# Will this change to a Trainium2 kernel pass its check?

The kernel runs 3 model parts in a row (electra, cnx2, lstm) on the 8 cores of one Trainium2 chip. It is written with Tile and Bass and kept as a source tree under src/, which a build step joins into one file. The check builds it, runs it in the instruction-level simulator with the race detector on, and compares the outputs with a reference. The source before the change passes.

## The change

~~~diff
--- a/src/cnx2/down.py
+++ b/src/cnx2/down.py
@@ -6,6 +6,7 @@
 def run(k, b, port, loads):
     nc, w, hid, ys = k.nc, k.sb(f"c{b}_wdown"), k.sb(f"c{b}_hid"), k.sb(f"c{b}_ys")
     lo = HALO if b == 0 else 0
+    loads(k.stream.gate(behind=hid[:, 0, :1]))
     banks = [k.ps(t, [P, T], F32, "down") for t in range(CT)]
     with section(k, f"down{b}") as s:
         for t, ps in enumerate(banks):
@@ -27,7 +28,6 @@
         s.finished("pe", w, hid)
         s.finished("act", *banks[1::2], ys)
         s.finished("dve", *banks[::2], COLS[b].tile(k), ys)
-    loads(k.stream.gate())
     port.scatter(ys[:].rearrange("p s t c -> p s (t c)"), "R p S c -> S p R c")
 def prepare(k):
     ys = k.sb("c0_ys")
--- a/src/cnx2/grn.py
+++ b/src/cnx2/grn.py
@@ -1,19 +1,8 @@
 from src.common.matmul import group
 from src.common.types import ALU, AXIS, CORES, F32, P
 from src.common.warm import spin
-from src.cnx2.config import EPS, FF, FM
+from src.cnx2.config import FF, FM
 from src.cnx2.plan import COLS
-def run(k, b, port):
-    nc, g = k.nc, k.sb(f"c{b}_grn")
-    size, one, ones = g[:, 1, :], k.sb(f"c{b}_sum1"), k.sb("ones_f")
-    ps = k.ps(6, [P, 1], F32, "size")
-    for m in range(FM):
-        nc.gpsimd.tensor_tensor(size[:, m : m + 1], g[:, 0, m : m + 1], k.sb("half")[:], ALU.pow)
-        if m == FM - 1:
-            spin(k, 7, 5)
-        group(k, ps[:1, :], [(ones[:, :1], size[:, m : m + 1])], start=m == 0, stop=m == FM - 1)
-    nc.vector.tensor_scalar_add(one[:], ps[:1, :], EPS * FF / CORES)
-    port.gather(one[:], "R o c -> S o R c")
 def scale(k, b):
     nc, g, hid, sums, ones = k.nc, k.sb(f"c{b}_grn"), k.sb(f"c{b}_hid"), k.sb(f"c{b}_sums"), k.sb("ones_f")
     size, factor, small = g[:, 1, :], g[:, 2, :], g[:, 3, :]
--- a/src/cnx2/up.py
+++ b/src/cnx2/up.py
@@ -1,25 +1,40 @@
 from src.common.matmul import group
 from src.common.section import section
-from src.common.types import ACT, ALU, F32, P
-from src.cnx2.config import CT, FM, T
+from src.common.types import ACT, ALU, BANK_F32, CORES, F32, P
+from src.common.warm import turn_over
+from src.cnx2.config import CT, EPS, FF, FM, T
 from src.cnx2.plan import COLS
-def run(k, b, loads):
+def run(k, b, port, loads):
     nc, w, h, hid, g, sq = k.nc, *(k.sb(f"c{b}_{x}") for x in ("wup", "hTa", "hid", "grn", "sq"))
-    banks = [k.ps(3 + m, [P, T], F32, "up") for m in range(FM)]
+    half, ones = k.sb("half"), k.sb("ones_f")
+    loads(k.stream.gate(behind=h[:, 0, 0, :1]))
+    banks, total = [k.ps(3 + m, [P, T], F32, "up") for m in range(FM)], k.ps(6, [P, 1], F32, "size")
+    def size(m):
+        s.wait(nc.tensor, "pool", m + 1)
+        return group(k, total[:1, :], [(ones[:, :1], g[:, 1, m : m + 1])], start=m == 0, stop=m == FM - 1)
     with section(k, f"up{b}") as s:
         for m, ps in enumerate(banks):
             last = group(k, ps[:, :], [(w[:, t, m * P : (m + 1) * P], h[:, :, t, :]) for t in range(CT)])
             s.wait(nc.scalar, "pe", s.done(last, "pe"))
             gelu = nc.scalar.activation(hid[:, m, :], ps[:, :], ACT.Gelu_apprx_tanh, bias=COLS[b].col(k, "b_up", m))
             s.wait(nc.vector, "act", s.done(gelu, "act"))
-            if m:
-                s.wait(nc.vector, "dve", m)
+            s.wait(nc.vector, "dve", m)
             square = nc.vector.scalar_tensor_tensor(
                 sq[:], hid[:, m, :], 1.0, hid[:, m, :], ALU.mult, ALU.mult, accum_out=g[:, 0, m : m + 1]
             )
-            s.done(square, "dve")
-        s.finished("pe", w, h)
+            s.wait(nc.gpsimd, "dve", s.done(square, "dve"))
+            s.done(nc.gpsimd.tensor_tensor(g[:, 1, m : m + 1], g[:, 0, m : m + 1], half[:], ALU.pow), "pool")
+        rest = k.ps(7, [P, BANK_F32], F32, "spin")
+        for m in range(FM):
+            if m == FM - 1:
+                turn_over(k, rest, 5)
+            last = size(m)
+        s.done(last, "pe")
+        s.finished("pe", w, h, total, rest, ones, k.sb("zeros"))
         s.finished("act", *banks, COLS[b].tile(k))
-        s.finished("dve", hid, sq, g)
-    loads(k.stream.gate())
+        s.finished("dve", hid, sq)
+        s.finished("pool", g, half)
+    one = k.sb(f"c{b}_sum1")
+    nc.vector.tensor_scalar_add(one[:], total[:1, :], EPS * FF / CORES)
+    port.gather(one[:], "R o c -> S o R c")
 
--- a/src/common/stream.py
+++ b/src/common/stream.py
@@ -1,11 +1,15 @@
 from src.common.order import after
+from src.common.types import F32
 RING = 16
 class Stream:
     def __init__(self, k):
         self.k, self.count = k, 0
         self.ring = [k.tc.alloc_semaphore(f"stream_{i}") for i in range(RING)]
-    def gate(self):
-        return self.k.nc.tensor.nop()
+    def gate(self, behind=None):
+        if behind is None:
+            return self.k.nc.tensor.nop()
+        ps = self.k.ps(7, [1, 1], F32, "probe")
+        return self.k.nc.tensor.matmul(ps[:, :], behind, behind, start=True, stop=True)
     def load(self, tile, pairs, queue="sp", gate=None):
         sem = self.ring[self.count % RING]
         self.count += 1
--- a/src/common/warm.py
+++ b/src/common/warm.py
@@ -1,6 +1,8 @@
 from src.common.types import BANK_F32, F32, P
-def spin(k, bank, count, cols=BANK_F32):
-    z, ps = k.sb("zeros"), k.ps(bank, [P, BANK_F32], F32, "spin")
+def turn_over(k, ps, count):
+    z = k.sb("zeros")
     for i in range(count):
-        k.nc.tensor.matmul(ps[:, :cols], z[:, :P], z[:, :cols], start=i == 0, stop=i == count - 1)
+        k.nc.tensor.matmul(ps[:, :], z[:, :P], z[:, :], start=i == 0, stop=i == count - 1)
+def spin(k, bank, count):
+    turn_over(k, k.ps(bank, [P, BANK_F32], F32, "spin"), count)
 
--- a/src/lstm/cell.py
+++ b/src/lstm/cell.py
@@ -1,19 +1,22 @@
+from src.common.section import section
 from src.common.types import ACT, ALU, BF16, P
 from src.lstm.config import CU
-def update(k, step, ps):
+def update(k, step, ps, ahead):
     nc, i = k.nc, step % 2
-    s, t, c, hb = k.sb(f"l_s{i}"), k.sb(f"l_t{i}"), k.sb("l_c"), k.sb(f"l_hb{i}")
-    nc.scalar.activation(s[:], ps[:], ACT.Sigmoid)
-    nc.vector.scalar_tensor_tensor(t[:, 0, :], s[:, 2, :], -0.5, s[:, 0, :], ALU.add, ALU.mult)
-    nc.vector.tensor_mul(t[:, 1, :], s[:, 1, :], c[:])
-    nc.vector.tensor_add(c[:], t[:, 0, :], t[:, 1, :])
-    nc.scalar.activation(t[:, 2, :], c[:], ACT.Tanh, scale=2.0)
-    nc.vector.tensor_mul(hb[:], s[:, 3, :], t[:, 2, :])
-    return hb
-def turn(k, step, hb):
-    i = step % 2
-    ps, hs = k.ps(2, [P, P], BF16, "hT"), k.sb(f"l_hs{i}")
-    k.nc.tensor.transpose(ps[:CU, :], hb[:, :], k.sb("ident")[:, :])
-    k.nc.vector.tensor_copy(hs[:], ps[:CU, :])
+    s, t, c, hb, hs = k.sb(f"l_s{i}"), k.sb(f"l_t{i}"), k.sb("l_c"), k.sb(f"l_hb{i}"), k.sb(f"l_hs{i}")
+    ps_t, ident, v = k.ps(2, [P, P], BF16, "hT"), k.sb("ident"), nc.vector
+    ahead()
+    with section(k, "cell") as x:
+        x.wait(v, "act", x.done(nc.scalar.activation(s[:], ps[:], ACT.Sigmoid), "act"))
+        x.done(v.scalar_tensor_tensor(t[:, 0, :], s[:, 2, :], -0.5, s[:, 0, :], ALU.add, ALU.mult), "dve")
+        x.wait(v, "dve", x.done(v.tensor_mul(t[:, 1, :], s[:, 1, :], c[:]), "dve"))
+        x.wait(nc.scalar, "dve", x.done(v.tensor_add(c[:], t[:, 0, :], t[:, 1, :]), "dve"))
+        x.wait(v, "act", x.done(nc.scalar.activation(t[:, 2, :], c[:], ACT.Tanh, scale=2.0), "act"))
+        x.wait(nc.tensor, "dve", x.done(v.tensor_mul(hb[:], s[:, 3, :], t[:, 2, :]), "dve"))
+        x.wait(v, "pe", x.done(nc.tensor.transpose(ps_t[:CU, :], hb[:, :], ident[:, :]), "pe"))
+        x.done(v.tensor_copy(hs[:], ps_t[:CU, :]), "dve")
+        x.finished("act", ps)
+        x.finished("dve", s, t, c, hb, hs, ps_t)
+        x.finished("pe", ident)
     return hs
 
--- a/src/lstm/plan.py
+++ b/src/lstm/plan.py
@@ -24,8 +24,8 @@
 def of(k, c, name):
     return k.sb(f"l{c % SETS}_{name}")
 SPANS = [
-    *[Span(f"l_win{t}", (P, GATES, HS), BF16, "c0_conv", "l_recur") for t in range(KT)],
-    *[Span(f"l_wback{r}", (P, GATES, HS), BF16, "c0_down", "l_recur") for r in range(KR)],
+    *[Span(f"l_win{t}", (P, GATES, HS), BF16, "e_ffn", "l_recur") for t in range(KT)],
+    *[Span(f"l_wback{r}", (P, GATES, HS), BF16, "c0_up", "l_recur") for r in range(KR)],
     Span("l_bin", (1, GATES, HS), BF16, "c0_conv", "l_recur"),
     Span("l_h0", (B, H), BF16, "c0_conv", "l_begin"),
     Span("l_c0", (P, HS), BF16, "c0_conv", "l_begin"),
@@ -42,8 +42,8 @@
     *[Span(f"l_hs{i}", (CU, P), BF16, "l_begin", "l_recur") for i in range(2)],
     Span("l_wo", (P, KR, HS), BF16, "c0_conv", "l_out"),
     Span("l_brow", (1, HS + H), BF16, "c0_conv", "l_out"),
-    *[Span(f"l_wmup{t}", (P, 3, FS), BF16, "l_recur", "l_out") for t in range(HT // 3)],
-    *[Span(f"l_wmdown{m}", (P, H), BF16, "l_recur", "l_out") for m in range(FM)],
+    *[Span(f"l_wmup{t}", (P, 3, FS), BF16, "c1_conv", "l_out") for t in range(HT // 3)],
+    *[Span(f"l_wmdown{m}", (P, H), BF16, "c1_up", "l_out") for m in range(FM)],
     Span("l_pick", (ROWS, Q), BF16, "begin", "l_out"),
     Span("l_y", (ROWS, PARTS, H), BF16, "begin", "l_out"),
     *COLS.spans,
--- a/src/lstm/recur.py
+++ b/src/lstm/recur.py
@@ -1,4 +1,4 @@
-from src.lstm.cell import turn, update
+from src.lstm.cell import update
 from src.lstm.config import B, CH, CU, STEPS
 from src.lstm.gates import Gates
 AHEAD = 6
@@ -7,22 +7,20 @@
     gates = Gates(k, 0, lambda t: got[:, 0, t, :B])
     gates.state(stop=False)
     return gates
-def run(k, now, load, between):
+def run(k, now, between):
     h, x = k.sb("l_h"), k.sb("l_xT")
     for step in range(STEPS):
         slot = h[:, step + 1].rearrange("p (a j) b -> p a (j b)", j=CH)
         with k.exchange.open(slot, stream="state") as port:
             now.state() if step else now.inputs(stop=True)
-            load(step)
-            hb = update(k, step, now.ps)
-            now = None
+            then = None
             if step + 1 < STEPS:
                 rows = slice((step + 1) * B, (step + 2) * B)
-                now = Gates(k, step + 1, lambda t, rows=rows: x[:, t, rows])
-                now.inputs(AHEAD)
-            hs = turn(k, step, hb)
+                then = Gates(k, step + 1, lambda t, rows=rows: x[:, t, rows])
+            hs = update(k, step, now.ps, lambda: then and then.inputs(AHEAD))
             port.gather(hs[:], "R (p a) c -> S (R p) a c", a=CU // 16)
-            if now:
-                now.inputs()
+            if then:
+                then.inputs()
+            now = then
         between(step)
 
--- a/src/lstm/tail.py
+++ b/src/lstm/tail.py
@@ -39,12 +39,6 @@
         elif step == 11:
             self.open_proj(2)
             norm.turned(k, 1)
-    def load(self, step):
-        k = self.k
-        if step < 4:
-            plan.load_up(k, k.stream.gate(), step)
-        elif step < 7:
-            plan.load_down(k, k.stream.gate(), step - 4)
     def rest(self):
         k = self.k
         with norm.open_turn(k, 1) as port:
@@ -59,7 +53,6 @@
         mlp.partial(k, 1, (1, 2))
         with mlp.open_down(k, 1) as port:
             mlp.scatter(k, 1, port)
-        output.rows(k, 1)
         opened, src = output.open_send(k, range(1), "out0", behind=plan.of(k, 2, "nTa")[:1, 0, 0, :1])
         with opened as send:
             send([src])
@@ -68,6 +61,7 @@
             mlp.partial(k, 2)
             mlp.scatter(k, 2, port)
         output.store(k, 0)
+        output.rows(k, 1)
         banks = output.open_rows(k, 2)
         opened, src = output.open_send(k, range(1, 3), "out1")
         with opened as send:
--- a/src/schedule.py
+++ b/src/schedule.py
@@ -41,6 +41,7 @@
     gate = k.stream.gate()
     for b in range(2):
         c_plan.load_weights(k, b, gate)
+    l_plan.load_input(k, gate, range(6))
     y = ffn.ffn(k)
     taps.build(k, 0)
     taps.bias(k, 0)
@@ -49,15 +50,15 @@
     conv.take(k)
 LOADS = {
     "begin": (
-        lambda k, g: l_plan.load_input(k, g, range(5)),
-        lambda k, g: l_plan.load_offset(k, g),
+        lambda k, g: l_plan.load_input(k, g, range(6, 12)),
+        lambda k, g: [l_plan.load_offset(k, g), *(l_plan.load_up(k, g, i) for i in range(4))],
     ),
     "up": (
-        lambda k, g: l_plan.load_input(k, g, range(5, 12)),
-        lambda k, g: l_plan.load_state(k, g, range(4, 12)),
+        lambda k, g: l_plan.load_state(k, g, range(8)),
+        lambda k, g: [l_plan.load_down(k, g, m) for m in range(3)],
     ),
     "down": (
-        lambda k, g: l_plan.load_state(k, g, range(4)),
+        lambda k, g: l_plan.load_state(k, g, range(8, 12)),
         lambda k, g: [l_plan.load_small(k, g), l_plan.load_proj(k, g)],
     ),
 }
@@ -80,14 +81,12 @@
     spin(k, 7, 11)
     with ex(k.sb(f"c{b}_sums")[:]) as port:
         k.stage(f"c{b}_up")
-        up.run(k, b, loads["up"])
-        if b == 0:
-            begin.count(k)
-        else:
-            e_output.store(k)
-        grn.run(k, b, port)
+        up.run(k, b, port, loads["up"])
     if b:
         begin.select(k)
+        e_output.store(k)
+    else:
+        begin.count(k)
     spin(k, 7, 5)
     with ex(k.sb(f"c{b}_yr")[:]) as port:
         k.stage(f"c{b}_down")
@@ -118,7 +117,7 @@
     spin(k, 6, 5)
     begin.take_input(k)
     tail = Tail(k)
-    recur.run(k, gates, tail.load, tail.between)
+    recur.run(k, gates, tail.between)
     k.stage("l_out")
     tail.rest()
 def run(k):
~~~

## Review

The diff moves lstm/cell.py and the size sums of cnx2/up.py into section(k, ...), with s.wait, s.done and s.finished. The question is where section is defined, and which other callers use its waits and counts.

~~~text
$ grep -rnE 'section\(|def (wait|done|finished)|import section|class Section' src
src/electra/ffn.py:2:from src.common.section import section
src/electra/ffn.py:20:    with section(k, "ffn") as s:
src/cnx2/down.py:2:from src.common.section import section
src/cnx2/down.py:10:    with section(k, f"down{b}") as s:
src/cnx2/up.py:2:from src.common.section import section
src/cnx2/up.py:9:    with section(k, f"up{b}") as s:
src/common/section.py:9:class Section:
src/common/section.py:20:    def done(self, inst, flag):
src/common/section.py:22:    def wait(self, engine, flag, count):
src/common/section.py:27:    def finished(self, flag, *tiles):
src/common/section.py:31:def section(k, name):
~~~

The grep gave src/common/section.py lines 9 to 31 for the class and its methods, with callers in electra/ffn.py, cnx2/down.py and cnx2/up.py. Which semaphores do done and wait use, how do counts start over, and what are the finished tiles released behind?

~~~text
$ cat -n src/common/section.py | sed -n '1,60p'
1	from contextlib import contextmanager
2	class Flag:
3	    def __init__(self, k, name):
4	        self.sem, self.count = k.tc.alloc_semaphore(name), 0
5	    def raise_by(self, inst):
6	        inst.then_inc(self.sem, 1)
7	        self.count += 1
8	        return self.count
9	class Section:
10	    def __init__(self, k, name):
11	        self.k, self.name, self.flags, self.tiles, self.seen = k, name, {}, {}, {}
12	    def flag(self, name):
13	        if name not in self.flags:
14	            pool = self.k.flags
15	            if name not in pool:
16	                pool[name] = Flag(self.k, f"flag_{name}")
17	            pool[name].count = 0
18	            self.flags[name], self.tiles[name] = pool[name], []
19	        return self.flags[name]
20	    def done(self, inst, flag):
21	        return self.flag(flag).raise_by(inst)
22	    def wait(self, engine, flag, count):
23	        key = (id(engine), flag)
24	        if count > self.seen.get(key, 0):
25	            self.seen[key] = count
26	            engine.wait_ge(self.flag(flag).sem, count)
27	    def finished(self, flag, *tiles):
28	        self.flag(flag)
29	        self.tiles[flag] += [t[:] for t in tiles]
30	@contextmanager
31	def section(k, name):
32	    s, done = Section(k, name), {}
33	    with k.tc.tile_critical(name=name, done=done):
34	        yield s
35	        for flag, tiles in s.tiles.items():
36	            done[(s.flags[flag].sem, s.flags[flag].count)] = tiles
~~~

section.py lines 12-36 pool one semaphore per flag name, set the Python count to 0 on first use in a section, and give final counts with tiles to tile_critical. The question is where tile_critical is defined.

~~~text
$ grep -rnE tile_critical lib/concourse
(library or docs, not printed)
~~~

section.py did not show a clearing of the pooled semaphores. Which pages under docs describe tile_critical, its done map and semaphore clears?

~~~text
$ grep -rnE 'tile_critical|sem_clear|done=' docs
(library or docs, not printed)
~~~

The library grep gave the stub at line 849 of tile_rust.pyi; the docs grep gave 02-tile.md lines 118-173, which say that done values count from entry and that Tile adds no waits between the instructions of the body. Which obligations does a done section carry: entry waits, reuse of a semaphore, unlisted tiles, waits within one engine?

~~~text
$ cat -n docs/trainium-docs/programming-models/02-tile.md | sed -n '116,176p'
(library or docs, not printed)
~~~

02-tile.md lines 147-172 showed that a listed semaphore's count at entry is added to the body's own wait_ge, and that listed tiles have to be finished at their listed value. In the diff k.sb places the tiles: how does src/common/arena.py, if present, place Spans and free them between stages?

~~~text
$ cat -n src/common/arena.py | sed -n '1,70p'
1	from dataclasses import dataclass
2	import concourse.bass as bass
3	from src.common.stages import ORDER, STAGES
4	from src.common.types import BANK, size_of
5	ALIGN = 64
6	LIMIT = 207 * 1024
7	@dataclass(frozen=True)
8	class Span:
9	    name: str
10	    shape: tuple
11	    dtype: object
12	    born: str
13	    dies: str
14	    @property
15	    def bytes(self):
16	        n = size_of(self.dtype)
17	        for d in self.shape[1:]:
18	            n *= d
19	        return -(-n // ALIGN) * ALIGN
20	    def meets(self, other):
21	        return ORDER[self.born] <= ORDER[other.dies] and ORDER[other.born] <= ORDER[self.dies]
22	def place(spans):
23	    placed, at = [], {}
24	    for s in sorted(spans, key=lambda s: (-s.bytes, ORDER[s.born], s.name)):
25	        assert s.name not in at, s.name
26	        taken = sorted((at[t.name], at[t.name] + t.bytes) for t in placed if s.meets(t))
27	        off = 0
28	        for lo, hi in taken:
29	            if off + s.bytes <= lo:
30	                break
31	            off = max(off, hi)
32	        at[s.name] = off
33	        placed.append(s)
34	    return at
35	class Arena:
36	    def __init__(self, tc, stack, spans):
37	        self.spans = {s.name: s for s in spans}
38	        self.at = place(spans)
39	        self.top = max(self.at[s.name] + s.bytes for s in spans)
40	        assert self.top <= LIMIT, f"the plan needs {self.top} bytes of {LIMIT}"
41	        self.sbuf = stack.enter_context(tc.tile_pool(name="arena", bufs=1))
42	        self.psum = stack.enter_context(tc.tile_pool(name="banks", bufs=1, space=bass.MemoryType.PSUM))
43	        self.tiles, self.count, self.now = {}, 0, 0
44	    def stage(self, name):
45	        assert ORDER[name] >= self.now, name
46	        self.now = ORDER[name]
47	    def __call__(self, name):
48	        s = self.spans[name]
49	        assert ORDER[s.born] <= self.now <= ORDER[s.dies], f"{name} is not in use in stage {STAGES[self.now]}"
50	        if name not in self.tiles:
51	            self.tiles[name] = self.sbuf.tile(list(s.shape), s.dtype, name=name, offset=self.at[name])
52	        return self.tiles[name]
53	    def bank(self, first, shape, dtype, name):
54	        self.count += 1
55	        return self.psum.tile(list(shape), dtype, name=f"{name}_{self.count}", offset=first * BANK)
~~~

arena.py lines 20-40 place spans largest first where stages meet, assert a limit of 207*1024 bytes, and line 49 asserts that a tile is used inside its stages. The diff moves births to e_ffn, c0_up, c1_conv and c1_up. Which spans and stages does the whole of src declare?

~~~text
$ grep -rnE 'Span\(|STAGES =|ORDER =|^ +"[a-z0-9_]+",( "|$)' src
src/electra/plan.py:9:    *[Span(f"e_x{t}", (P, D), BF16, "begin", "e_qkv") for t in range(NT)],
src/electra/plan.py:10:    Span("e_xT", (P, KT, T), BF16, "e_qkv", "e_attn"),
src/electra/plan.py:11:    Span("e_wqk", (P, KT, 2 * E), BF16, "begin", "e_qkv"),
src/electra/plan.py:12:    Span("e_wv", (P, KT, E), BF16, "begin", "e_attn"),
src/electra/plan.py:13:    Span("e_brow", (1, 3 * E), BF16, "begin", "e_attn"),
src/electra/plan.py:14:    Span("e_qT", (E, T), BF16, "e_qkv", "e_attn"),
src/electra/plan.py:15:    Span("e_kT", (E, T), BF16, "e_qkv", "e_attn"),
src/electra/plan.py:16:    Span("e_v", (P, NT, E), BF16, "e_qkv", "e_attn"),
src/electra/plan.py:17:    *[Span(f"e_p{i}", (P, T), BF16, "e_attn", "e_attn") for i in range(NT)],
src/electra/plan.py:18:    *[Span(f"e_pT{i}", (P, NT, P), BF16, "e_attn", "e_attn") for i in range(2)],
src/electra/plan.py:19:    Span("e_soft", (P, NT, 4), F32, "e_attn", "e_attn"),
src/electra/plan.py:20:    Span("e_oT", (E, T + HALO), BF16, "begin", "e_attn"),
src/electra/plan.py:21:    Span("e_mix", (E, CORES, NR), BF16, "e_attn", "e_proj"),
src/electra/plan.py:22:    Span("e_mixT", (P, KT, NR), BF16, "e_attn", "e_proj"),
src/electra/plan.py:23:    Span("e_res", (NR, D), BF16, "begin", "e_proj"),
src/electra/plan.py:24:    Span("e_wo", (P, KT, D), BF16, "begin", "e_proj"),
src/electra/plan.py:25:    Span("e_orow", (1, 2 * D), BF16, "begin", "e_ffn"),
src/electra/plan.py:26:    Span("e_n", (NR, D), BF16, "e_proj", "e_out"),
src/electra/plan.py:27:    Span("e_x1T", (P, KT, NR), BF16, "e_proj", "e_ffn"),
src/electra/plan.py:28:    *[Span(f"e_wup{q}", (P, KT, FF // PIECES), BF16, "begin", "e_ffn") for q in range(PIECES)],
src/electra/plan.py:29:    *[Span(f"e_wdown{q}", (P, FT // PIECES, D), BF16, "begin", "e_ffn") for q in range(PIECES)],
src/electra/plan.py:30:    Span("e_hid", (P, FT, NR), BF16, "e_ffn", "e_ffn"),
src/electra/plan.py:31:    Span("e_st", (P, 2, 6), F32, "e_proj", "e_out"),
src/electra/plan.py:32:    Span("e_mv", (P, 4), F32, "e_proj", "e_out"),
src/electra/plan.py:33:    Span("e_yT", (P, KT, NR), BF16, "e_out", "c0_conv"),
src/electra/plan.py:34:    Span("e_y", (NR, CORES, D), BF16, "begin", "l_recur"),
src/cnx2/plan.py:15:        Span(c + "wup", (P, CT, FS), BF16, "begin", c + "up"),
src/cnx2/plan.py:16:        Span(c + "wdown", (P, FM, D), BF16, "begin", c + "down"),
src/cnx2/plan.py:17:        Span(c + "diag", (P, CT, TAPS, P), BF16, "begin", c + "conv"),
src/cnx2/plan.py:18:        Span(c + "bl", (P, CT), F32, "begin", c + "sum"),
src/cnx2/plan.py:19:        *([Span(c + "x", (P, CT, WIDE), BF16, "c0_sum", c + "conv")] if b else []),
src/cnx2/plan.py:20:        Span(c + "res", (P, CT, cols), F32, "e_out" if b == 0 else "c0_sum", c + "sum"),
src/cnx2/plan.py:21:        Span(c + "n", (OWN, D), BF16, c + "conv", c + "conv"),
src/cnx2/plan.py:22:        Span(c + "hT", (P, CT, OWN), BF16, c + "conv", c + "up"),
src/cnx2/plan.py:23:        Span(c + "hTa", (P, CORES, CT, OWN), BF16, "e_ffn" if b == 0 else "c0_down", c + "up"),
src/cnx2/plan.py:24:        Span(c + "hid", (P, FM, T), BF16, c + "up", c + "down"),
src/cnx2/plan.py:25:        Span(c + "sq", (P, T), BF16, c + "up", c + "up"),
src/cnx2/plan.py:26:        Span(c + "grn", (P, 4, FM), F32, c + "up", c + "down"),
src/cnx2/plan.py:27:        Span(c + "sum1", (1, 1), F32, c + "up", c + "down"),
src/cnx2/plan.py:28:        Span(c + "sums", (1, CORES, 1), F32, c + "conv", c + "down"),
(94 lines in all)
~~~

The grep printed the electra spans and the cnx2 spans up to plan.py line 28, such as c0_hid from c0_up to c0_down and e_wdown until e_ffn, but stopped before the lstm spans and the stage list. In the diff src/schedule.py holds the loads: at which stage and after which engine work does each moved load now stand?

~~~text
$ cat -n src/schedule.py | sed -n '28,107p'
28	    qkv.project(k)
29	    k.stage("e_attn")
30	    with k.exchange.open(k.sb("e_mixT")[:]) as port:
31	        attention.attend(k)
32	        port.scatter(k.sb("e_mix")[:], "R (p a) S c -> S (R p) a c", a=4)
33	    k.nc.scalar.preload_act_table(ACT.Gelu_apprx_tanh)
34	    k.stage("e_proj")
35	    e_plan.COLS.build(k, 6)
36	    ps = proj.open_sums(k)
37	    c_plan.COLS[0].build(k, 7)
38	    spin(k, 5, 12)
39	    proj.project(k, ps)
40	    k.stage("e_ffn")
41	    gate = k.stream.gate()
42	    for b in range(2):
43	        c_plan.load_weights(k, b, gate)
44	    y = ffn.ffn(k)
45	    taps.build(k, 0)
46	    taps.bias(k, 0)
47	    k.stage("e_out")
48	    ffn.finish(k, y)
49	    conv.take(k)
50	LOADS = {
51	    "begin": (
52	        lambda k, g: l_plan.load_input(k, g, range(5)),
53	        lambda k, g: l_plan.load_offset(k, g),
54	    ),
55	    "up": (
56	        lambda k, g: l_plan.load_input(k, g, range(5, 12)),
57	        lambda k, g: l_plan.load_state(k, g, range(4, 12)),
58	    ),
59	    "down": (
60	        lambda k, g: l_plan.load_state(k, g, range(4)),
61	        lambda k, g: [l_plan.load_small(k, g), l_plan.load_proj(k, g)],
62	    ),
63	}
64	def block(k, b):
65	    ex, loads = k.exchange.open, {name: lambda g, f=f: f[b](k, g) for name, f in LOADS.items()}
66	    with ex(k.sb(f"c{b}_hTa")[:]) as port:
67	        k.stage(f"c{b}_conv")
68	        loads["begin"](k.stream.gate())
69	        if b == 0:
70	            down.prepare(k)
71	        conv.run(k, b, port)
72	    if b == 0:
73	        c_plan.COLS[1].build(k, 6)
74	        e_output.rows(k)
75	        conv.residual(k)
76	        taps.bias(k, 1)
77	        taps.build(k, 1, range(4))
78	    if b:
79	        l_output.clear(k)
80	    spin(k, 7, 11)
81	    with ex(k.sb(f"c{b}_sums")[:]) as port:
82	        k.stage(f"c{b}_up")
83	        up.run(k, b, loads["up"])
84	        if b == 0:
85	            begin.count(k)
86	        else:
87	            e_output.store(k)
88	        grn.run(k, b, port)
89	    if b:
90	        begin.select(k)
91	    spin(k, 7, 5)
92	    with ex(k.sb(f"c{b}_yr")[:]) as port:
93	        k.stage(f"c{b}_down")
94	        grn.scale(k, b)
95	        down.run(k, b, port, loads["down"])
96	    if b == 0:
97	        taps.build(k, 1, range(4, 6))
98	    else:
99	        begin.double_gate(k, [f"l_win{t}" for t in range(12)])
100	    spin(k, 7, 13)
101	def cnx2(k):
102	    block(k, 0)
103	    k.stage("c0_sum")
104	    e_output.send(k, k.sb("c0_yr")[:1, 0, :1])
105	    total.first(k)
106	    block(k, 1)
107	    with k.exchange.open(k.sb("l_xg")[:]) as port:
~~~

schedule.py lines 41-49 put the ffn gate ahead of c_plan.load_weights at e_ffn, and lines 82-95 call up.run and down.run after their k.stage. What do the stream loads do with their ring and gate?

~~~text
$ grep -rnE . src/common/stream.py
1:from src.common.order import after
2:RING = 16
3:class Stream:
4:    def __init__(self, k):
5:        self.k, self.count = k, 0
6:        self.ring = [k.tc.alloc_semaphore(f"stream_{i}") for i in range(RING)]
7:    def gate(self):
8:        return self.k.nc.tensor.nop()
9:    def load(self, tile, pairs, queue="sp", gate=None):
10:        sem = self.ring[self.count % RING]
11:        self.count += 1
12:        engine = {"sp": self.k.nc.sync, "act": self.k.nc.scalar}[queue]
13:        with self.k.tc.tile_critical(name="load", done={(sem, 16 * len(pairs)): [tile[:]]}) as section:
14:            for out, in_ in pairs:
15:                engine.dma_start(out=out, in_=in_).then_inc(sem, 16)
16:        if gate:
17:            after(self.k, section, gate, "loads run between exchanges")
~~~

stream.py lines 9-17 list each load's exact count and tile in its own tile_critical with done, so by 02-tile.md line 157 an increment on a reused ring semaphore waits for the prior count. The diff also moves output.rows(k, 1) in lstm/tail.py: which banks do the lstm files open?

~~~text
$ grep -rnE '\.ps\(|def (rows|open_rows|store|open_send|partial|scatter|open_down|rest|open_proj|between|load_[a-z]+|run|state|inputs)|\.load\(|^[A-Z_]+ = |^[A-Z]+, |self\.ps|proj\[|bank' src/lstm
src/lstm/gates.py:6:        self.ps = k.ps(step % 2, [P, GATES, CU], F32, "gates")
src/lstm/gates.py:12:            out = self.ps[B * j : B * (j + 1), :, :]
src/lstm/gates.py:15:    def inputs(self, count=None, stop=False):
src/lstm/gates.py:20:    def state(self, stop=True):
src/lstm/recur.py:4:AHEAD = 6
src/lstm/recur.py:10:def run(k, now, load, between):
src/lstm/proj.py:7:        self.ps = k.ps(3, [P, HS], F32, "z")
src/lstm/proj.py:10:            out = self.ps[B * t : B * (t + 1), :]
src/lstm/proj.py:12:    def inputs(self):
src/lstm/proj.py:17:    def states(self):
src/lstm/config.py:2:STEPS = 12
src/lstm/config.py:3:B = 32
src/lstm/config.py:4:T = STEPS * B
src/lstm/config.py:5:H = 1536
src/lstm/config.py:6:IN = 768
src/lstm/config.py:7:KT = 2 * IN // P
src/lstm/config.py:8:CT = IN // P
src/lstm/config.py:9:HS = H // CORES
src/lstm/config.py:10:KR = H // P
src/lstm/config.py:11:HT = H // P
src/lstm/config.py:12:GATES = 4
src/lstm/config.py:13:CH = 4
src/lstm/config.py:14:CU = HS // CH
src/lstm/config.py:15:FF = 3072
src/lstm/config.py:16:FS = FF // CORES
src/lstm/config.py:17:FM = FS // P
src/lstm/config.py:18:EPS = 1e-5
src/lstm/config.py:19:POS = 48
src/lstm/config.py:20:PART = 4
src/lstm/config.py:21:PARTS = STEPS // PART
src/lstm/config.py:22:ROWS = PART * B
src/lstm/config.py:23:Q = ROWS // CORES
src/lstm/config.py:24:ZP = HS // 2
src/lstm/config.py:25:ZW = ZP + 6
src/lstm/config.py:26:NW = 2 * HS
src/lstm/config.py:27:NN = H // NW
src/lstm/output.py:6:def open_rows(k, c):
src/lstm/output.py:7:    zr, banks = of(k, c, "zr"), []
src/lstm/output.py:9:        ps = k.ps((4, 5, 6, 7)[n], [P, NW], F32, "last")
src/lstm/output.py:14:        banks.append(ps)
(76 lines in all)
~~~

The grep printed output.py lines 6, 7, 9 and 14, with banks 4 to 7 for rows opened by open_rows, and gates.py line 6 with bank step % 2, distinct from bank 2 in the cell. Does output.rows touch PSUM banks that open_rows would reuse after the move, and which tiles does output.store read?

~~~text
$ cat -n src/lstm/output.py | sed -n '1,75p'
1	from src.common.clear import clear as clear_slots
2	from src.common.matmul import copy, group
3	from src.common.types import BF16, F32, P
4	from src.lstm.config import HS, NN, NW, Q, ROWS, ZP
5	from src.lstm.plan import of
6	def open_rows(k, c):
7	    zr, banks = of(k, c, "zr"), []
8	    for n in range(NN):
9	        ps = k.ps((4, 5, 6, 7)[n], [P, NW], F32, "last")
10	        bias = k.sb("l_brow")[:, HS + n * NW : HS + (n + 1) * NW]
11	        group(k, ps[:Q, :], [(k.sb("ones")[:1, :Q], bias)], stop=False)
12	        z = zr[:, 2 * n : 2 * n + 2, :ZP].bitcast(BF16)
13	        group(k, ps[:Q, :].rearrange("p (r n) -> p r n", n=HS), [(k.sb("ident")[:Q, :Q], z)], start=False, stop=False)
14	        banks.append(ps)
15	    return banks
16	def close_rows(k, c, banks):
17	    y, out = of(k, c, "yr"), k.sb("l_y")
18	    for n, ps in enumerate(banks):
19	        cols = slice(n * NW, (n + 1) * NW)
20	        group(k, ps[:Q, :], [(k.sb("l_pick")[:], y[:, cols])], start=False)
21	        copy(k, out[:Q, c, cols], ps[:Q, :], act=n % 2)
22	def rows(k, c):
23	    close_rows(k, c, open_rows(k, c))
24	def clear(k):
25	    clear_slots(k, k.sb("l_y")[:])
26	def open_send(k, parts, stream, behind=None):
27	    y = k.sb("l_y")[:, parts.start : parts.stop, :]
28	    return k.exchange.open_rank0([(y, lambda r: y[r * Q : (r + 1) * Q])], stream, behind), y[:Q]
29	def store(k, c):
30	    k.nc.sync.dma_start(out=k.outs[2][c * ROWS : (c + 1) * ROWS, :], in_=k.sb("l_y")[:, c, :])
~~~

output.py lines 22-23 open and close their own banks, so the moved rows call holds none across mlp; store(k, 0) reads l_y of part 0. In up.py g is finished at the pool count although PE reads g[:, 1] later. Does anything write size before the sums arrive, does any spin pass cols, what is the width of zeros, and how are stages ordered?

~~~text
$ grep -rnE '\bsize\b|\bfactor\b|\bcols=|"zeros"|STAGES|ORDER =|"c0_down", "c0_sum"|^    "c1_up"|sums\[' src
src/cnx2/grn.py:8:    size, one, ones = g[:, 1, :], k.sb(f"c{b}_sum1"), k.sb("ones_f")
src/cnx2/grn.py:9:    ps = k.ps(6, [P, 1], F32, "size")
src/cnx2/grn.py:11:        nc.gpsimd.tensor_tensor(size[:, m : m + 1], g[:, 0, m : m + 1], k.sb("half")[:], ALU.pow)
src/cnx2/grn.py:14:        group(k, ps[:1, :], [(ones[:, :1], size[:, m : m + 1])], start=m == 0, stop=m == FM - 1)
src/cnx2/grn.py:19:    size, factor, small = g[:, 1, :], g[:, 2, :], g[:, 3, :]
src/cnx2/grn.py:20:    nc.vector.scalar_tensor_tensor(factor, size, float(FF), COLS[b].cols(k, "grn"), ALU.mult, ALU.mult)
src/cnx2/grn.py:22:    group(k, tot[:, :], [(ones[:1, :], sums[:].rearrange("o r c -> o (r c)"))])
src/cnx2/grn.py:26:    nc.vector.tensor_scalar(factor, factor, small[:, 1:2], 1.0, ALU.mult, ALU.add)
src/cnx2/grn.py:28:        nc.vector.tensor_scalar_mul(hid[:, m, :], hid[:, m, :], factor[:, m : m + 1])
src/common/stages.py:1:STAGES = (
src/common/stages.py:4:    "c0_conv", "c0_up", "c0_down", "c0_sum",
src/common/stages.py:8:ORDER = {name: i for i, name in enumerate(STAGES)}
src/common/stages.py:9:LAST = STAGES[-1]
src/common/clear.py:2:    zeros = k.sb("zeros")[: slots.shape[0], :256]
src/common/warm.py:2:def spin(k, bank, count, cols=BANK_F32):
src/common/warm.py:3:    z, ps = k.sb("zeros"), k.ps(bank, [P, BANK_F32], F32, "spin")
src/common/arena.py:3:from src.common.stages import ORDER, STAGES
src/common/arena.py:49:        assert ORDER[s.born] <= self.now <= ORDER[s.dies], f"{name} is not in use in stage {STAGES[self.now]}"
src/common/consts.py:6:    Span("zeros", (P, 512), BF16, "begin", LAST),
src/common/consts.py:16:    v.memset(k.sb("zeros")[:], 0.0)
src/lstm/tail.py:8:        self.sums[c] = proj.open_part(self.k, c)
~~~

The grep shows scale writing factor at grn.py lines 20 and 26 and only reading size; zeros is 512 columns; no call with cols= was printed, though spin may be called positionally. Lines 4 and 8 of stages.py keep c0_up before c0_down. The total of the arena, stages.py lines 5-7, and exchange sources were not read and stay open. Does the changed kernel pass?

## Verdict

1. The change puts the size sums and the cell into sections with done counts, starts loads earlier and gates some behind a matmul.
2. Pooled flags: section.py 12-36 resets only the Python count; 02-tile.md 157 adds the entry count to body waits and orders increments across sections. No semaphore race follows. The same rule covers the ring in stream.py 9-15.
3. Cell: DVE waits act 1, dve 2, act 2, pe 1; ACT waits dve 3; PE waits dve 4. Each cross-engine read has its wait, and the final dve 5 covers the listed tiles. Gates use banks 0 and 1 (gates.py 6), the transpose bank 2.
4. up.py: PE, ACT, DVE, GpSimd, PE is a forward chain without a cycle. The tile g is finished at pool FM although PE reads g[:, 1] later. That weighs most. grn.py 19-28 writes g[:, 2] and g[:, 3] and reads g[:, 1], so no overwrite was found there. The next owner of those bytes likely follows the sums exchange.
5. Spans: moved loads stand at or after their new births (arena.py 49, schedule.py 40-95). Pool tiles on reused bytes are likely ordered by Tile.
6. output.rows(k, 1) opens and closes its own banks (output.py 22-23).
7. Open: the arena total against 207*1024 and the exchange code, weighed as unlikely to fail. The result is likely a pass.

Forecast: passes.

## The check

~~~text
tile_stack_electra_cnx2_lstm.py: 45 modules, 1409 lines
Relative error of output 0 in the simulator: 4.383e-03
Relative error of output 1 in the simulator: 5.747e-03
Relative error of output 2 in the simulator: 6.816e-03
1 passed
~~~

## What the pass rests on

The check passed with three outputs within tolerance, but a pass does not show which order carries it. The diff has a PE wait in size(m) of cnx2/up.py, between GpSimd's pow into g[:, 1] and the sum that reads it. Does the check fail without this wait, and with which message?

In cnx2/up.py, size(m) makes PE wait for pool m + 1 before the matmul reads g[:, 1, m]. GpSimd writes that column with pow inside the same section. By 02-tile.md line 118, Tile adds no waits between the instructions of the body, so this wait is what replaced the order that Tile gave to the old grn.run. The up matmuls run ahead of the pow through the waits of ACT, DVE and GpSimd, but neither they nor PE's place in its queue put the pow ahead of the sum. Without the wait, the write on GpSimd and the read on PE should be a data race, or an unwritten column should be read if PE gets there first.

~~~diff
--- a/src/cnx2/up.py
+++ b/src/cnx2/up.py
@@ -10,7 +10,6 @@
     loads(k.stream.gate(behind=h[:, 0, 0, :1]))
     banks, total = [k.ps(3 + m, [P, T], F32, "up") for m in range(FM)], k.ps(6, [P, 1], F32, "size")
     def size(m):
-        s.wait(nc.tensor, "pool", m + 1)
         return group(k, total[:1, :], [(ones[:, :1], g[:, 1, m : m + 1])], start=m == 0, stop=m == FM - 1)
     with section(k, f"up{b}") as s:
         for m, ps in enumerate(banks):
~~~

The build should succeed and the simulator run should fail. The likely message is a data race from the race detector between the GpSimd pow and the PE size matmul on c0_grn; an uninitialized read of that tile is the less likely form.

~~~text
tile_stack_electra_cnx2_lstm.py: 45 modules, 1408 lines
E   concourse.bass_interp.WorkerRaceCondition: Worker process crashed during simulation: 1 (exit code 1), 2 (exit code 1), 3 (exit code 1), 4 (exit code 1), 5 (exit code 1), 6 (exit code 1), 7 (exit code 1), 8 (exit code 1)
E   Worker 1 raised bass_rust.RaceCondition: Single-core race (core 0)
E   READ(c0_grn_970) without proper synchronization with prior op WRITE(c0_grn_970) which is Pool instruction #25, but this READ is only synchronized with Pool instructions through #19.
E   Prior Instruction I-1031 :  PL TensorTensor wait:S[flag_dve]>=1 out=[dt.float32@c0_grn_970_set+3:[[12, 128], [1, 1]]] in=[dt.float32@c0_grn_970_set:[[12, 128], [1, 1]], dt.float32@half_158_set:[[1, 128], [1, 1]]] op=AluOpType.pow  update:S[flag_pool]++1 layer=timed_kernel
E   Current Instruction I-1059 :  PE Matmult wait:S[Activation_88]>=29 out=[dt.float32@size_63_1017_set:[[1, 1], [1, 1]]] in=[dt.float32@c0_grn_970_set+3:[[12, 128], [1, 1]], dt.float32@ones_f_154_set:[[128, 128], [1, 1]]] start_tensor_calc=True stop_tensor_calc=False tile_size=(128, 32) tile_position=(0, 0)  layer=timed_kernel
E   Prior WRITE AP: PhysicalAccessPattern(ap=[[12, 128], [1, 1]], offset=3, dtype=dt.float32, dynamic_ap_info=None, memref='c0_grn_970', memsetref='c0_grn_970_set', shape_register=None, bass_ap=None)
E   Current READ AP: PhysicalAccessPattern(ap=[[12, 128], [1, 1]], offset=3, dtype=dt.float32, dynamic_ap_info=None, memref='c0_grn_970', memsetref='c0_grn_970_set', shape_register=None, bass_ap=None)
E   Shadow view of prior WRITE:686
E   Shadow view of current READ:686
E   Prior Instruction Traceback:
E     File "test_sim_stack_electra_cnx2_lstm.py", line 1161, in test_tile_stack_electra_cnx2_lstm
E       _rtest()
E     File "test_sim_stack_electra_cnx2_lstm.py", line 867, in test_tile_stack_electra_cnx2_lstm
E       _ret = tile_stack_electra_cnx2_lstm_kernel(tc, ins, outs)
E     File "src/main.py:8, in tile_stack_electra_cnx2_lstm_kernel
E       schedule__run(common_kernel__Kernel(tc, ins, outs, stack, schedule__spans()))
E     File "src/schedule.py:127, in schedule__run
E       schedule__cnx2(k)
E     File "src/schedule.py:101, in schedule__cnx2
E       schedule__block(k, 0)
E     File "src/schedule.py:84, in schedule__block
E       cnx2_up__run(k, b, port, loads["up"])
E     File "src/cnx2/up.py:25, in cnx2_up__run
E       s.done(nc.gpsimd.tensor_tensor(g[:, 1, m : m + 1], g[:, 0, m : m + 1], half[:], common_types__ALU.pow), "pool")
E   Current Instruction Traceback:
E     File "test_sim_stack_electra_cnx2_lstm.py", line 1161, in test_tile_stack_electra_cnx2_lstm
E       _rtest()
E     File "test_sim_stack_electra_cnx2_lstm.py", line 867, in test_tile_stack_electra_cnx2_lstm
E       _ret = tile_stack_electra_cnx2_lstm_kernel(tc, ins, outs)
E     File "src/main.py:8, in tile_stack_electra_cnx2_lstm_kernel
E       schedule__run(common_kernel__Kernel(tc, ins, outs, stack, schedule__spans()))
E     File "src/schedule.py:127, in schedule__run
E       schedule__cnx2(k)
E     File "src/schedule.py:101, in schedule__cnx2
E       schedule__block(k, 0)
E     File "src/schedule.py:84, in schedule__block
E       cnx2_up__run(k, b, port, loads["up"])
E     File "src/cnx2/up.py:30, in cnx2_up__run
E       last = size(m)
E     File "src/cnx2/up.py:13, in size
...
E     File "src/common/matmul.py:5, in common_matmul__group
E       last = k.nc.tensor.matmul(out, lhsT, rhs, start=start and i == 0, stop=stop and i == len(pairs) - 1)
E   caused by RuntimeError: in instruction I-1059: OpDebugInfo(OpDebugInfoData { op_name: None, tensorizer_id: None, filename: Some("tile_stack_electra_cnx2_lstm.py"), lineno: Some(217), bass_funcname: Some("common_matmul__group"), kernel_name: Some("test_tile_stack_electra_cnx2_lstm:timed_kernel"), 
E   (The other workers' errors are in this exception's `raised`, and on stderr.)
1 failed
~~~

## Why

In src/cnx2/up.py the changed kernel holds two things in one section: GpSimd's pow, which writes g[:, 1, m], and the PE matmul that sums it. By 02-tile.md, Tile puts no waits between the instructions of such a body. The pow raises flag_pool, and size(m) makes PE wait for count m + 1. With that wait the check passed. With that line alone removed, worker 1 raised RaceCondition on c0_grn: PE's read was synchronized with Pool instructions through #19, while the write was #25. The runs do not isolate the waits in src/lstm/cell.py, the matmul gates, the earlier span births or the ring in src/common/stream.py. In these runs, PE's sum over the GRN sizes held where its read was ordered behind GpSimd's pow, and raced where that order was missing.

Read before the verdict: src/common/section.py:1-60, docs/trainium-docs/programming-models/02-tile.md:116-176, src/common/arena.py:1-70, src/schedule.py:28-107, src/lstm/output.py:1-75.
